# Will this change to a Trainium2 kernel pass its check?

The kernel runs 3 model parts in a row (starcoder3, gmlpb, pe) on the 8 cores of one Trainium2 chip. It is written with Tile and Bass and kept as a source tree under src/, which a build step joins into one file. The check builds it, runs it in the instruction-level simulator with the race detector on, and compares the outputs with a reference. The source before the change passes.

## The change

~~~diff
--- a/src/common/setup.py
+++ b/src/common/setup.py
@@ -1,7 +1,7 @@
 from src.common import consts
 from src.common.flip import flip
 from src.common.kern import BF16, F32
-from src.common.order import section
+from src.common.order import Ring, section
 NAMES = (("ident", 128), ("ones", 128), ("causal", 128), ("window", 128), ("half_turn", 128), ("pair_turn", 128), ("wide", 256), ("pick", 256))
 def place(k, offset):
     at = k.mem.place
@@ -42,10 +42,15 @@
 def table(k, function):
     with section(k, f"table_{function}"):
         k.ACT.mark(k.act.activation(k.mem["scratch"][:, 0:1], k.mem["minus_half"][:, 0:1], function))
+def idle(k, n, banks):
+    bank = banks.take(k.PE)
+    for i in range(n):
+        moving = k.mem["ident"][:, 0:1].to_broadcast([128, 512])
+        last = k.pe.matmul(k.bank(bank), k.mem["ident"][:], moving, start=True, stop=True)
+    banks.free(k.PE.mark(last))
 def warm(k, n, name, bank=7):
     with section(k, f"warm_{name}"):
-        for i in range(n):
-            moving = k.mem["ident"][:, 0:1].to_broadcast([128, 512])
-            last = k.pe.matmul(k.bank(bank), k.mem["ident"][:], moving, start=True, stop=True)
-        k.over(k.PE.mark(last), bank)
+        banks = Ring([bank])
+        idle(k, n, banks)
+        banks.over(k)
 
--- a/src/pe/attend.py
+++ b/src/pe/attend.py
@@ -2,6 +2,7 @@
 from src.common.attention import Attention, Tile
 from src.common.order import Ring
 from src.common.parts import Parts
+from src.common.setup import idle
 from src.common.weave import run as run_woven
 from src.common.weave import weave
 from src.pe.config import COLS, DIM, HEADS, P, TILES, TOKENS
@@ -29,7 +30,9 @@
         parts.group(f"pe_part{t}{j}", m[f"pe_part{t}{j}"][:], pairs, mixed[t])
     def pieces(i):
         t, one = divmod(i - HEADS - 2, HEADS)
-        others = [lambda mixed, work=extra.pop(0): work(banks)] if extra else []
+        others = [lambda mixed: idle(k, 2, banks)]
+        if extra:
+            others.insert(0, lambda mixed, work=extra.pop(0): work(banks))
         return others + ([lambda mixed: project(t, one, mixed)] if 0 <= t < TILES else [])
     def mixed_out(t):
         return m["pe_mix"][:, P * t : P * t + P], k.bank(OUT)[:, 0:P]
--- a/src/pe/layer.py
+++ b/src/pe/layer.py
@@ -3,7 +3,7 @@
 from src.common.order import Ring, section
 from src.common.parts import Parts
 from src.common.root import LastOutput, Output
-from src.common.setup import table
+from src.common.setup import idle, table, warm
 from src.gmlpb import rows
 from src.pe import attend, enter, loads, mlp, owned, qkv
 from src.pe.config import COLS, TILES
@@ -46,11 +46,13 @@
         owned.base(k, 0, lambda cols: m["gm_y"][0:48, :])
         k.rest.fill("pe_parts")
         with section(k, "pe_mid"):
-            sums, turns = Ring([0, 1]), Ring([2, 3])
+            sums, turns, spare = Ring([0, 1]), Ring([2, 3]), Ring([4])
             ready = owned.collect_attention(k, sums)
+            idle(k, 8, spare)
             owned.norm(k, ready, turns)
             sums.over(k)
             turns.over(k)
+            spare.over(k)
         table(k, ACT.Gelu_apprx_tanh)
         meet.gather_turned(m["pe_h2"][:], m["pe_h2_own"])
         owned.base(k, 1, lambda cols: m["pe_x4"][:, cols])
@@ -66,6 +68,7 @@
         send_parts(k, meet, [(t, j) for j in range(COLS) for t in range(TILES)])
         for one in high:
             one.write()
+        warm(k, 6, "end")
         for j in range(COLS):
             with section(k, f"pe_end{j}"):
                 k.over(owned.collect_piece(k, j, m[f"pe_y{j}"][:], Ring([j])), f"pe_y{j}")
~~~

## Review

The change adds dummy matmuls through a new idle helper in src/common/setup.py, in src/pe/attend.py and in src/pe/layer.py. This look is to find how the helper's Ring, take, free and over are defined in src/common/order.py and what each orders.

~~~text
$ cat -n src/common/order.py | sed -n '1,80p'
1	from contextlib import contextmanager
2	class Line:
3	    def __init__(self, k, engine, name):
4	        self.k, self.engine, self.count = k, engine, 0
5	        self.sem = k.tc.alloc_semaphore(name)
6	    def mark(self, instruction):
7	        instruction.then_inc(self.sem, 1)
8	        self.count += 1
9	        return self, self.count, self.k.section_id
10	    def wait(self, *points):
11	        for point in points:
12	            if isinstance(point, list):
13	                self.wait(*point)
14	            elif point and point[2] == self.k.section_id:
15	                self.engine.wait_ge(point[0].sem, point[1])
16	    def wait_own(self):
17	        self.engine.wait_ge(self.sem, self.count)
18	class Ring:
19	    def __init__(self, buffers):
20	        self.buffers, self.credit, self.turn, self.at = list(buffers), [None] * len(buffers), 0, 0
21	    def take(self, writer):
22	        self.at = self.turn % len(self.buffers)
23	        self.turn += 1
24	        writer.wait(self.credit[self.at])
25	        return self.buffers[self.at]
26	    def free(self, points, at=None):
27	        self.credit[self.at if at is None else at] = points
28	    def over(self, k):
29	        for name, points in zip(self.buffers, self.credit):
30	            if points:
31	                k.over(points, name)
32	@contextmanager
33	def section(k, name):
34	    k.section_id += 1
35	    for line in k.lines:
36	        line.count = 0
37	    k.touched, k.listed, k.users, done = {}, {}, {}, {}
38	    with k.tc.tile_critical(name=name, done=done):
39	        yield
40	        unnamed = set(k.users) - {tensor[:].tensor.name for tensor in k.touched.values()}
41	        assert not unnamed, f"{unnamed} not named in the section: Tile would wait for everything"
42	        for name, tensor in k.touched.items():
43	            points = k.listed.get(name) or k.ends(tensor)
44	            for point in points:
45	                done.setdefault((point[0].sem, point[1]), []).append(tensor[:])
46	        for line in k.lines:
47	            if line.count:
48	                done.setdefault((line.sem, line.count), [])
49	    k.touched = k.listed = None
~~~

Ring.take waits on the credit of the next slot, Ring.free writes the credit of the slot taken last unless at is given (lines 21 to 27), and Ring.over names only slots holding points. This look is to find who takes and frees banks in src/pe/attend.py, and in which order.

~~~text
$ cat -n src/pe/attend.py | sed -n '1,70p'
1	from src.common.arena import BANKS
2	from src.common.attention import Attention, Tile
3	from src.common.order import Ring
4	from src.common.parts import Parts
5	from src.common.weave import run as run_woven
6	from src.common.weave import weave
7	from src.pe.config import COLS, DIM, HEADS, P, TILES, TOKENS
8	OUT = BANKS["mixed"]
9	def query_tile(k, t, head):
10	    m, dims, bank = k.mem, slice(DIM * head, DIM * head + DIM), OUT
11	    return Tile(
12	        query=lambda: m["pe_q"][dims, P * t : P * t + P],
13	        keys=lambda: m["pe_k"][dims, :],
14	        masks=[],
15	        value=lambda j: m["pe_v"][:, j, dims],
16	        n=TILES,
17	        out=lambda: k.bank(bank)[dims, 0:P],
18	        bank=bank,
19	        last=head == HEADS - 1,
20	    )
21	def run(k, extra):
22	    m = k.mem
23	    weights, turned = Ring([f"pe_p{i}" for i in range(3)]), Ring([f"pe_pT{i}" for i in range(3)])
24	    att, banks = Attention(k, Ring(BANKS["scores"]), weights, turned, Ring(BANKS["turned"]), m["small"]), Ring(BANKS["beside"])
25	    parts = Parts(k, banks)
26	    def project(t, j, mixed):
27	        cols = slice(512 * j, 512 * j + 512)
28	        pairs = [(m["pe_mix"][:, P * t : P * t + P], m["pe_wo"][:, 0, cols])]
29	        parts.group(f"pe_part{t}{j}", m[f"pe_part{t}{j}"][:], pairs, mixed[t])
30	    def pieces(i):
31	        t, one = divmod(i - HEADS - 2, HEADS)
32	        others = [lambda mixed, work=extra.pop(0): work(banks)] if extra else []
33	        return others + ([lambda mixed: project(t, one, mixed)] if 0 <= t < TILES else [])
34	    def mixed_out(t):
35	        return m["pe_mix"][:, P * t : P * t + P], k.bank(OUT)[:, 0:P]
36	    def everything():
37	        steps = [query_tile(k, t, head) for t in range(TILES) for head in range(HEADS)]
38	        mixed = yield from weave(k, att, steps, HEADS, mixed_out, pieces)
39	        for i in range(len(steps) + 2, HEADS * (TILES + 1) + 2):
40	            for piece in pieces(i):
41	                piece(mixed)
42	        yield
43	    run_woven(k, "pe_att", att, banks, HEADS * TILES + 3, everything(), "pe_mix")
44	    assert COLS == HEADS and TOKENS == P * TILES
~~~

This look is to find which sections, banks and tables surround the new idle and warm lines in src/pe/layer.py.

~~~text
$ cat -n src/pe/layer.py | sed -n '1,80p'
1	from src.common.exchange import meeting
2	from src.common.kern import ACT
3	from src.common.order import Ring, section
4	from src.common.parts import Parts
5	from src.common.root import LastOutput, Output
6	from src.common.setup import table
7	from src.gmlpb import rows
8	from src.pe import attend, enter, loads, mlp, owned, qkv
9	from src.pe.config import COLS, TILES
10	def early_loads(k):
11	    k.stream.send([loads.tables(k), loads.w_qkv(k), loads.weights(k, "o")])
12	def late_loads(k):
13	    k.stream.send([loads.repeated(k, "pe_scales", ("ls_a", "ls_m")), loads.repeated(k, "pe_bias", ("b_o", "b_down"))])
14	    k.stream.send([loads.weights(k, "down"), loads.weights(k, "up")])
15	def send_parts(k, meet, pieces):
16	    for t, j in pieces:
17	        meet.scatter_rows(k.mem[f"pe_recv{t}{j}"][:], k.mem[f"pe_part{t}{j}"][:])
18	def run(k, before):
19	    m = k.mem
20	    y1 = Output(k, "y1", lambda t: m["gm_y"][16 * t : 16 * t + 16, :], 512, k.outs[1][:, :], range(4))
21	    halves = [m[f"pe_out{j}"] for j in range(COLS)]
22	    y2 = LastOutput(k, halves, lambda t, cols: m[f"pe_y{cols.start // 512}"][16 * t : 16 * t + 16, :], k.outs[2], range(TILES))
23	    with meeting(k, [m["pe_h"][:], y1.all[:]]) as meet:
24	        rows.collect(k, 1, "gm_y")
25	        k.rest.fill("pe_norm")
26	        enter.stats(k)
27	        enter.norm(k)
28	        meet.gather_turned(m["pe_h"][:], m["pe_h_own"])
29	        y1.send(meet)
30	    for one in (*before, y1):
31	        one.write()
32	    k.rest.fill("pe_h")
33	    late_loads(k)
34	    qkv.run(k)
35	    table(k, ACT.Exp)
36	    owned.scale(k, 0)
37	    k.rest.fill("pe_qkv")
38	    recv = [m[f"pe_recv{t}{j}"][:] for t in range(TILES) for j in range(COLS)]
39	    high = [k.rest.output(range(2)), k.rest.output(range(2, 5))]
40	    with meeting(k, recv + [m["pe_h2"][:], high[0].all[:], *k.rest.buffers(range(3, 5))], refills=False) as meet:
41	        k.rest.send(meet, range(3, 5))
42	        owned.scale(k, 1)
43	        attend.run(k, k.rest.pieces(3))
44	        send_parts(k, meet, [(t, j) for t in range(TILES) for j in range(COLS)])
45	        high[0].send(meet)
46	        owned.base(k, 0, lambda cols: m["gm_y"][0:48, :])
47	        k.rest.fill("pe_parts")
48	        with section(k, "pe_mid"):
49	            sums, turns = Ring([0, 1]), Ring([2, 3])
50	            ready = owned.collect_attention(k, sums)
51	            owned.norm(k, ready, turns)
52	            sums.over(k)
53	            turns.over(k)
54	        table(k, ACT.Gelu_apprx_tanh)
55	        meet.gather_turned(m["pe_h2"][:], m["pe_h2_own"])
56	        owned.base(k, 1, lambda cols: m["pe_x4"][:, cols])
57	        k.rest.fill("pe_h2")
58	    with meeting(k, recv + [high[1].all[:]] + [half[:] for half in halves], refills=False) as meet:
59	        high[1].send(meet)
60	        with section(k, "pe_mlp"):
61	            banks, parts = Ring([0, 1, 2, 3]), Parts(k, Ring([4, 5, 6, 7]))
62	            ready = mlp.up(k, banks)
63	            mlp.down(k, parts, ready[-1])
64	            banks.over(k)
65	            parts.banks.over(k)
66	        send_parts(k, meet, [(t, j) for j in range(COLS) for t in range(TILES)])
67	        for one in high:
68	            one.write()
69	        for j in range(COLS):
70	            with section(k, f"pe_end{j}"):
71	                k.over(owned.collect_piece(k, j, m[f"pe_y{j}"][:], Ring([j])), f"pe_y{j}")
72	            y2.send(meet, j)
73	    for j in range(COLS):
74	        y2.write(j)
~~~

The diff adds idle at every pieces(i), taking from Ring(BANKS["beside"]) that project and the rest work share, and Ring([4]) in pe_mid. Hazards: a bank shared by two live groups, a free on the wrong slot, a PE order block. How does src/common/weave.py place pieces between attention steps?

~~~text
$ cat -n src/common/weave.py | sed -n '1,60p'
1	from src.common.order import section
2	def weave(k, att, steps, heads, mixed_out, pieces, act_turns=lambda i: i % 3 == 2):
3	    mixed, n = {}, len(steps)
4	    for i in range(n + 2):
5	        work = list(pieces(i))
6	        for following in ([steps[0]] if i == 0 else []) + steps[i + 1 : i + 2]:
7	            att.begin(following)
8	        if i < n:
9	            att.middle(steps[i])
10	        for piece in work[: len(work) // 2]:
11	            piece(mixed)
12	        if 0 < i <= n:
13	            att.turn(steps[i - 1], act_turns(i))
14	        for piece in work[len(work) // 2 :]:
15	            piece(mixed)
16	        if i > 1:
17	            before = steps[i - 2]
18	            done = att.product(before)
19	            if before.last:
20	                u = (i - 2) // heads
21	                out, psum = mixed_out(u)
22	                k.ACT.wait(done)
23	                mixed[u] = att.out_credit[before.bank] = k.ACT.mark(k.act.copy(out, psum))
24	        yield i
25	    return mixed
26	def run(k, name, att, banks, iterations, it, mix):
27	    with section(k, name):
28	        for _ in range(iterations):
29	            next(it)
30	        att.over()
31	        banks.over(k)
32	        ends = [(line, line.count, k.section_id) for line in (k.PE, k.ACT) if line.count]
33	        k.over(ends, mix, *(bank for bank in att.outs if bank in k.touched))
~~~

Idle takes from a Ring that Parts also uses, so a slot freed by the wrong holder is one hazard. How does src/common/parts.py take, evict and free its bank?

~~~text
$ cat -n src/common/parts.py | sed -n '1,60p'
1	class Parts:
2	    def __init__(self, k, banks, engines=("act", "dve")):
3	        self.k, self.banks, self.turn, self.last = k, banks, 0, {}
4	        self.evacuate_by(engines)
5	    def evacuate_by(self, engines):
6	        k = self.k
7	        lines = {"act": (k.ACT, k.act.copy), "dve": (k.DVE, k.dve.tensor_copy)}
8	        self.engines = [lines[name] for name in engines]
9	    def group(self, name, out, pairs, ready=None):
10	        k = self.k
11	        bank = self.banks.take(k.PE)
12	        k.PE.wait(ready)
13	        psum = k.bank(bank)[0 : out.shape[0], :]
14	        for i, (w, m) in enumerate(pairs):
15	            product = k.pe.matmul(psum, w, m, start=i == 0, stop=i == len(pairs) - 1)
16	        product = k.PE.mark(product)
17	        line, copy = self.engines[self.turn % len(self.engines)]
18	        self.turn += 1
19	        line.wait(product)
20	        done = line.mark(copy(out, psum))
21	        self.banks.free(done)
22	        self.last.setdefault(name, {})[line] = done
23	        k.over(list(self.last[name].values()), name)
24	        return done
~~~

src/pe/attend.py names its banks through BANKS from src/common/arena.py, so two tiles on one bank is a hazard. Which bank numbers do scores, turned, beside and mixed hold?

~~~text
$ cat -n src/common/arena.py | sed -n '1,80p'
1	import math
2	from concourse import mybir
3	from src.stages import WHEN
4	SLAB = 207 * 1024
5	BANKS = {
6	    "scores": (0, 1),
7	    "turned": (2, 3),
8	    "mixed": 4,
9	    "beside": (5, 6, 7),
10	    "first_norm": (0, 1, 2, 3, 4),
11	    "queries": (2, 3, 4, 5, 6, 7),
12	    "rotation": (0, 1),
13	    "turn_a": (1, 2, 3),
14	    "hidden": (0, 1, 2, 3, 4, 5),
15	    "sums_b": (6, 7),
16	    "turn_b": (0, 1, 6, 7),
17	    "low": (4, 5, 6),
18	    "rest": (6, 7),
19	}
20	class Placed:
21	    def __init__(self, name, handle, touch):
22	        self.name, self.handle, self.touch, self.shape = name, handle, touch, handle.shape
23	    def __getitem__(self, key):
24	        self.touch(self.name, self.handle)
25	        return self.handle[key]
26	class Arena:
27	    def __init__(self, nc, touch):
28	        self.nc, self.touch = nc, touch
29	        self.base = -(-nc.sbuf_base // 32) * 32
30	        nc.alloc_sbuf_tensor("arena", [128, SLAB], mybir.dt.uint8)
31	        self.placed, self.tensors = [], {}
32	    def place(self, name, shape, dtype, offset, life):
33	        size, life = math.prod(shape[1:]) * mybir.dt.size(dtype), (WHEN[life[0]], WHEN[life[1]])
34	        assert offset % 32 == 0 and offset + size <= SLAB, (name, offset, size)
35	        for other, at, length, lives in self.placed:
36	            apart = at + length <= offset or offset + size <= at or lives[1] < life[0] or life[1] < lives[0]
37	            assert apart, f"{name} {offset, size, life} meets {other} {at, length, lives}"
38	        self.placed.append((name, offset, size, life))
39	        handle = self.nc.alloc_sbuf_tensor_at(name, list(shape), dtype, offset=self.base + offset)
40	        self.tensors[name] = Placed(name, handle, self.touch)
41	    def __getitem__(self, name):
42	        return self.tensors[name]
~~~

The lines show weave driving an Attention object whose score, turned and mixed banks lie beside the idle bank, so PE order is a hazard. Where does src/common/attention.py wait on PE, ACT and DVE points around its matmuls?

~~~text
$ cat -n src/common/attention.py | sed -n '1,80p'
1	from src.common.flip import flip
2	from src.common.softmax import exponent, scale_rows
3	class Tile:
4	    def __init__(self, query, keys, masks, value, n, out, bank, last, written=lambda: None):
5	        self.query, self.keys, self.masks, self.value, self.n = query, keys, masks, value, n
6	        self.out, self.bank, self.last, self.written = out, bank, last, written
7	class Attention:
8	    def __init__(self, k, scores, weights, turned, banks, small):
9	        self.k, self.scores, self.weights, self.turned, self.banks, self.small = k, scores, weights, turned, banks, small
10	        self.count, self.out_credit, self.last = 0, {}, {}
11	        self.outs = set()
12	    def begin(self, tile):
13	        k, width, keys = self.k, 128 * tile.n, tile.keys()
14	        scores = k.bank(self.scores.take(k.PE))[:, 0:width]
15	        view = scores if len(keys.shape) == 2 else scores.rearrange("q (t c p) -> q t c p", c=8, p=16)
16	        k.PE.wait(tile.written())
17	        last = k.pe.matmul(view, tile.query(), keys, start=True, stop=not tile.masks)
18	        for i, (at, mask) in enumerate(tile.masks):
19	            cols = scores[:, 128 * at : 128 * at + 128]
20	            last = k.pe.matmul(cols, k.mem["ident"][:], k.mem[mask][:], start=False, stop=i == len(tile.masks) - 1)
21	        tile.slot, at = self.count % len(self.weights.buffers), 2 * (self.count % 8)
22	        self.count += 1
23	        top, tile.total = self.small[:, at : at + 1], lambda: self.small[:, at + 1 : at + 2]
24	        free = self.weights.credit[tile.slot]
25	        tile.exp = exponent(k, self.p(tile), scores, top, tile.total(), k.PE.mark(last), free)
26	        self.scores.free(tile.exp)
27	        self.last[self.weights.buffers[tile.slot]] = tile.exp
28	    def p(self, tile):
29	        return self.k.mem[self.weights.buffers[tile.slot]][:, 0 : 128 * tile.n]
30	    def middle(self, tile):
31	        tile.scaled = scale_rows(self.k, self.p(tile), tile.total(), tile.exp)
32	        self.last[self.weights.buffers[tile.slot]] = tile.scaled
33	    def turn(self, tile, on_act):
34	        k, p = self.k, self.p(tile)
35	        bank = self.banks.take(k.PE)
36	        k.PE.wait(tile.scaled)
37	        blocks = [p[:, 128 * j : 128 * j + 128] for j in range(tile.n)]
38	        view, turned = flip(k, bank, blocks, k.mem["ident"][:], 128)
39	        self.weights.credit[tile.slot] = self.last[self.weights.buffers[tile.slot]] = turned
40	        line, copy = (k.ACT, k.act.copy) if on_act else (k.DVE, k.dve.tensor_copy)
41	        tile.turned = self.turned.take(line)
42	        tile.turned_at = self.turned.at
43	        line.wait(turned)
44	        tile.ready = line.mark(copy(self.pT(tile), view))
45	        self.banks.free(tile.ready)
46	        self.last[tile.turned] = tile.ready
47	    def pT(self, tile):
48	        return self.k.mem[tile.turned][:, 0 : 128 * tile.n].rearrange("p (n w) -> p n w", w=128)
49	    def product(self, tile):
50	        k, pT = self.k, self.pT(tile)
51	        k.PE.wait(tile.ready, self.out_credit.get(tile.bank))
52	        self.outs.add(tile.bank)
53	        for j in range(tile.n):
54	            last = k.pe.matmul(tile.out(), tile.value(j), pT[:, j, :], start=j == 0, stop=j == tile.n - 1)
55	        tile.done = k.PE.mark(last)
56	        self.turned.credit[tile.turned_at] = self.last[tile.turned] = tile.done
57	        return tile.done
58	    def over(self):
59	        self.scores.over(self.k)
60	        self.banks.over(self.k)
61	        for name, point in self.last.items():
62	            self.k.over(point, name)
~~~

In weave a piece's place depends on the length of work, and Parts.group frees through self.at, so a bank held across two pieces is the open hazard for Ring BANKS["beside"]. Which files define or use rest.pieces, warm, and Ring free or take calls?

~~~text
$ grep -rnE 'def pieces|\.pieces\(|warm\(|\.free\(|\.take\(|\.turn_at|\.rest\b.*=|\.at\b|\.credit\b|\.evacuate_by|idle' src
src/starcoder3/down.py:24:    m, rows, cols, bank = k.mem, chunk.rows, slice(512 * j, 512 * j + 512), banks.take(k.PE)
src/starcoder3/down.py:30:    banks.free(point)
src/starcoder3/config.py:19:        self.at = slice(first, first + n)
src/starcoder3/layer.py:31:        warm(k, 28, "start")
src/starcoder3/layer.py:65:        woven.parts.evacuate_by(("act",))
src/starcoder3/q.py:23:        self.begun.append((head, c, self.raws.at, point))
src/starcoder3/q.py:50:                banks.free(self.start(head, B, point), at=head)
src/starcoder3/rest.py:42:    def pieces(self, n):
src/starcoder3/attend.py:38:    def pieces(self, i):
src/starcoder3/residual.py:11:    m, rows, cols, bank = k.mem, chunk.rows, slice(512 * j, 512 * j + 512), banks.take(k.PE)
src/starcoder3/residual.py:15:    banks.free(k.DVE.mark(k.dve.tensor_tensor(x1[:, cols], psum, x1[:, cols], OP.add)))
src/pe/owned.py:22:    m, bank, cols = k.mem, banks.take(k.PE), slice(512 * j, 512 * j + 512)
src/pe/owned.py:26:    banks.free(point)
src/pe/layer.py:40:    with meeting(k, recv + [m["pe_h2"][:], high[0].all[:], *k.rest.buffers(range(3, 5))], refills=False) as meet:
src/pe/layer.py:43:        attend.run(k, k.rest.pieces(3))
src/pe/mlp.py:7:        bank = banks.take(k.PE)
src/pe/mlp.py:16:        banks.free(points[-1])
src/pe/attend.py:30:    def pieces(i):
src/pe/qkv.py:24:            begun.append((name, raw, raws.at, point))
src/pe/qkv.py:27:                value = m[raws.take(k.ACT)]
src/schedule.py:21:    k.rest = Rest(k, GAPS)
src/common/flip.py:22:    rows, bank = own.shape[-1], banks.take(k.PE)
src/common/flip.py:28:    banks.free(read)
src/common/parts.py:4:        self.evacuate_by(engines)
src/common/parts.py:11:        bank = self.banks.take(k.PE)
src/common/parts.py:21:        self.banks.free(done)
src/common/order.py:20:        self.buffers, self.credit, self.turn, self.at = list(buffers), [None] * len(buffers), 0, 0
src/common/order.py:22:        self.at = self.turn % len(self.buffers)
src/common/order.py:24:        writer.wait(self.credit[self.at])
src/common/order.py:25:        return self.buffers[self.at]
src/common/order.py:27:        self.credit[self.at if at is None else at] = points
src/common/order.py:29:        for name, points in zip(self.buffers, self.credit):
src/common/setup.py:45:def warm(k, n, name, bank=7):
src/common/rope.py:7:        raw = k.mem[self.raws.take(k.ACT)][:, 0 : psum.shape[-1]]
src/common/rope.py:12:        bank = k.bank(self.banks.take(k.PE))[:, 0:n]
src/common/rope.py:22:        self.banks.free(free)
src/common/rope.py:25:            self.raws.free([turned, free], at)
src/common/vectors.py:4:        self.k, self.at, self.used = k, {}, [0, 0]
src/common/vectors.py:11:            self.at[name] = (page, first, n)
src/common/vectors.py:18:            self.at[name] = (page, self.used[page], len(blocks))
(52 lines in all)
~~~

The grep points to src/starcoder3/rest.py line 42 for pieces. This read is to find whether one piece of the rest work takes a bank of the shared ring and frees it in another piece.

~~~text
$ cat -n src/starcoder3/rest.py | sed -n '1,70p'
1	from src.common.arena import BANKS
2	from src.common.order import Ring, section
3	from src.common.parts import Parts
4	from src.common.root import Output
5	from src.starcoder3 import down
6	from src.starcoder3.config import A, B, COLS, TILES
7	PIECES = COLS - 1
8	class Rest:
9	    def __init__(self, k, gaps):
10	        self.k, self.gaps, self.made, self.sent, self.summed, self.turn = k, gaps, 0, 0, 0, 0
11	    def fill(self, gap):
12	        n = self.gaps[gap]
13	        if not n:
14	            return
15	        k, groups = self.k, range(self.made, min(self.made + n, PIECES * TILES))
16	        if not groups:
17	            return self.sums(n)
18	        self.turn += 1
19	        with section(k, f"sc_rest{self.turn}"):
20	            parts = Parts(k, Ring(BANKS["rest"]), ("act",))
21	            for g in groups:
22	                down.group(k, parts, g // PIECES, 1 + g % PIECES)
23	            parts.banks.over(k)
24	        self.made = groups.stop
25	    def buffers(self, tiles):
26	        return [self.k.mem[f"sc_high_recv{t}"][:] for t in tiles]
27	    def send(self, meet, tiles):
28	        assert tiles.stop * PIECES <= self.made
29	        down.send(self.k, meet, "high", tiles)
30	        self.sent = tiles.stop
31	    def sums(self, n):
32	        k, last = self.k, PIECES if self.sent < TILES else 2 * PIECES
33	        steps = range(self.summed, min(self.summed + n, last))
34	        if not steps or self.sent < A.n:
35	            return
36	        with section(k, f"sc_sums{self.summed}"):
37	            banks = Ring(BANKS["rest"])
38	            for i in steps:
39	                down.high_rows(k, (A, B)[i // PIECES], 1 + i % PIECES, banks)
40	            banks.over(k)
41	        self.summed = steps.stop
42	    def pieces(self, n):
43	        steps = range(self.summed, self.summed + n)
44	        self.summed = steps.stop
45	        return [lambda banks, i=i: down.high_rows(self.k, (A, B)[i // PIECES], 1 + i % PIECES, banks) for i in steps]
46	    def output(self, tiles):
47	        k = self.k
48	        chunk = A if tiles.start < B.first else B
49	        def rows(t):
50	            first = 16 * (t - chunk.first)
51	            return k.mem[f"sc_x1{chunk.name}"][first : first + 16, :]
52	        out = k.outs[0][128 * tiles.start : 128 * tiles.stop, 512:]
53	        return Output(k, f"y0_high{tiles.start}", rows, 512 * COLS, out, tiles, 512)
~~~

The grep points to src/starcoder3/down.py line 24 for a take from a bank ring. This read is to find whether down.py marks and frees the bank in the same call that takes it.

~~~text
$ cat -n src/starcoder3/down.py | sed -n '1,50p'
1	from src.common.collect import add_parts, shifted
2	from src.common.kern import OP
3	from src.starcoder3.config import A, B, CHUNKS, COLS, P, ROWS, UP_BLOCKS
4	def group(k, parts, t, j, ready=None):
5	    m, chunk = k.mem, A if t < B.first else B
6	    hid, at = m[f"sc_hid{chunk.name}"], P * (t - chunk.first)
7	    pairs = [(hid[:, b, at : at + P], m[f"sc_wdown{b}"][:, 512 * j : 512 * j + 512]) for b in range(UP_BLOCKS)]
8	    if j == 0:
9	        parts.group(f"sc_low_part{t}", m[f"sc_low_part{t}"][:], pairs, ready)
10	    else:
11	        out = m[f"sc_high_part{t}"][:, 512 * (j - 1) : 512 * j]
12	        parts.group(f"sc_high_part{t}", out, pairs, ready)
13	def send(k, meet, which, tiles):
14	    for t in tiles:
15	        meet.scatter_rows(k.mem[f"sc_{which}_recv{t}"][:], k.mem[f"sc_{which}_part{t}"][:])
16	def low_rows(k, bank):
17	    m, cols = k.mem, slice(0, 512)
18	    received = [m[f"sc_low_recv{t}"][:] for t in range(5)]
19	    residual = [(shifted(k, c.rows, 16 * c.first, ROWS), m[f"sc_x1{c.name}"][:, cols]) for c in CHUNKS]
20	    psum, summed = add_parts(k, bank, received, ROWS, residual)
21	    k.DVE.wait(summed)
22	    return k.DVE.mark(k.dve.tensor_copy(m["sc_y0"][:], psum))
23	def high_rows(k, chunk, j, banks):
24	    m, rows, cols, bank = k.mem, chunk.rows, slice(512 * j, 512 * j + 512), banks.take(k.PE)
25	    x1 = m[f"sc_x1{chunk.name}"]
26	    received = [m[f"sc_high_recv{t}"][:, 512 * (j - 1) : 512 * j] for t in chunk.tiles]
27	    psum, summed = add_parts(k, bank, received, rows, [])
28	    k.DVE.wait(summed)
29	    point = k.DVE.mark(k.dve.tensor_tensor(x1[:, cols], psum, x1[:, cols], OP.add))
30	    banks.free(point)
31	    return point
32	assert COLS == 6
~~~

The rest pieces take and free inside down.high_rows, lines 24 to 30, and Parts.group does the same. The idle piece also moves the rest work ahead of att.turn in iterations 1 and 2 (iteration 0 has no turn), so DVE and ACT order inside exponent and scale_rows is a hazard. Which waits do their lines in src/common/softmax.py hold?

~~~text
$ grep -rnE . src/common/softmax.py
1:from src.common.kern import ACT, AX, OP
2:def exponent(k, out, scores, top, total, ready, free):
3:    k.DVE.wait(ready)
4:    peak = k.DVE.mark(k.dve.tensor_reduce(top, scores, AX.X, OP.max, negate=True))
5:    k.ACT.wait(peak, free)
6:    return k.ACT.mark(k.act.activation(out, scores, ACT.Exp, bias=top, scale=1.0, accum_out=total))
7:def scale_rows(k, out, total, ready):
8:    k.DVE.wait(ready)
9:    k.DVE.mark(k.dve.reciprocal(total, total))
10:    k.DVE.wait_own()
11:    return k.DVE.mark(k.dve.tensor_scalar(out, out, total, None, OP.mult))
~~~

The softmax lines wait on passed points or on DVE's own count, not on PE counts by number. Does the changed kernel pass the check?

## Verdict

1. The change adds dummy matmuls, the last of each group marked: two per iteration in pe_att on BANKS["beside"], eight in pe_mid on bank 4, six in warm_end on bank 7.
2. Shared banks: arena.py lines 6 to 9 keep 5, 6, 7 apart from scores, turned and mixed. In pe_mid, sums holds 0 and 1, turns 2 and 3, so bank 4 is free.
3. Wrong free: Ring.free uses the slot taken last unless at is given. Parts.group (parts.py 11 to 21) and high_rows (down.py 24 to 30) take and free within one call, so no idle falls between.
4. Lost wait: idle's take makes PE wait for the credit of that bank, if there is one (a copy, an add or an earlier idle's PE mark); the next taker waits for idle's PE mark, which follows that wait.
5. Counts: Line.wait uses returned points (order.py lines 6 to 15).
6. Blocking: idle moves rest work before att.turn in iterations 1 and 2. Each wait still names an earlier point in program order; softmax.py and attention.py show no opposite order, so no cycle.
7. Between sections: weave.py line 33 lists bank 4, Ring.over lists bank 7 after pe_mlp, and spare.over lists bank 4.
8. The weightiest risk, a bank held across pieces, is closed by step 3. A pass is likely; the collective's library code was not read.

Forecast: passes.

## The check

~~~text
tile_stack_starcoder3_gmlpb_pe.py: 50 modules, 1943 lines
Relative error of output 0 in the simulator: 5.286e-03
Relative error of output 1 in the simulator: 7.848e-03
Relative error of output 2 in the simulator: 8.344e-03
1 passed
~~~

## What the pass rests on

The changed kernel passed, with output errors of 5.286e-03, 7.848e-03 and 8.344e-03. Safety rests likely most on the wait inside banks.take in idle, which keeps dummy matmuls off a bank whose sum is still unread. Does the check fail when idle rotates the ring without that wait?

In idle, banks.take makes PE wait for the credit of the bank, if there is one: a DVE add, a copy on ACT or DVE, or an earlier idle's PE mark. Without it, in pe_att, the fourth take (bank 5, iteration 1) follows the first rest sum on bank 5. PE has by then waited for exp of tile 0 and scaled of tile 0, and DVE issues that scaling before the add of the sum in iteration 0. Nothing then orders the read of bank 5 by the add before the idle matmul's write, so the race detector should stop the run there.

~~~diff
--- a/src/common/setup.py
+++ b/src/common/setup.py
@@ -43,7 +43,9 @@
     with section(k, f"table_{function}"):
         k.ACT.mark(k.act.activation(k.mem["scratch"][:, 0:1], k.mem["minus_half"][:, 0:1], function))
 def idle(k, n, banks):
-    bank = banks.take(k.PE)
+    banks.at = banks.turn % len(banks.buffers)
+    banks.turn += 1
+    bank = banks.buffers[banks.at]
     for i in range(n):
         moving = k.mem["ident"][:, 0:1].to_broadcast([128, 512])
         last = k.pe.matmul(k.bank(bank), k.mem["ident"][:], moving, start=True, stop=True)
~~~

Data race: the build should succeed, and the race detector should raise RaceCondition in pe_att on a PSUM bank of 5 to 7, likely bank5, between an idle matmul's write on PE and the DVE read of a rest sum.

~~~text
tile_stack_starcoder3_gmlpb_pe.py: 50 modules, 1945 lines
E   concourse.bass_interp.WorkerRaceCondition: Worker process crashed during simulation: 1 (exit code 1), 2 (exit code 1), 3 (exit code 1), 4 (exit code 1), 5 (exit code 1), 6 (exit code 1), 7 (exit code 1), 8 (exit code 1)
E   Worker 1 raised bass_rust.PsumBankConflict: PSUM bank conflict (core 0): DVE READ(bank5) and the earlier PE WRITE(bank5) both use PSUM bank 5, partitions 0-31, and nothing orders them: the earlier instruction is PE instruction #1402 and engine DVE is only synchronized with PE instructions through #1393. Two engines may not access one 2048-byte PSUM bank within the same 32-partition quadrant at the same time, reads included and whether or not their bytes overlap (here partitions 0-127 on PE and 0-31 on DVE): the bank is one single-ported RAM per partition and the hardware does not arbitrate. On trn2 the NEFF runs to completion and NRT reports TRAINIUM_NC_ERROR_TYPE_PSUM_COLLISION (NRT_EXEC_COMPLETED_WITH_ERR, code 1004), a colliding read can return corrupted data and a colliding Activation or DVE write is mostly dropped; measured for every pairing of a PE write, an Activation read or write and a DVE read or write in one block, clean across quadrants and across banks. Order the two with a semaphore wait, or put them on different banks. (neuron-cc's scheduler fences such pairs, in a
E   Prior Instruction I-4623 :  PE Matmult out=[dt.float32@bank5_set:[[512, 128], [1, 512]]] in=[dt.bfloat16@timed_kernel/ident_96_set:[[128, 128], [0, 512]], dt.bfloat16@timed_kernel/ident_96_set:[[128, 128], [1, 128]]] start_tensor_calc=True stop_tensor_calc=True tile_size=(128, 128) tile_position=(0, 0)  layer=timed_kernel
E   Current Instruction I-4600 : DVE TensorTensor wait:S[pe_line]>=253 out=[dt.bfloat16@timed_kernel/sc_x1A_151_set+1536:[[3072, 32], [1, 512]]] in=[dt.float32@bank5_set:[[512, 32], [1, 512]], dt.bfloat16@timed_kernel/sc_x1A_151_set+1536:[[3072, 32], [1, 512]]] op=AluOpType.add  update:S[dve_line]++1 layer=timed_kernel
E   Prior WRITE AP: PhysicalAccessPattern(ap=[[512, 128], [1, 512]], offset=0, dtype=dt.float32, dynamic_ap_info=None, memref='bank5', memsetref='bank5_set', shape_register=None, bass_ap=None)
E   Current READ AP: PhysicalAccessPattern(ap=[[512, 32], [1, 512]], offset=0, dtype=dt.float32, dynamic_ap_info=None, memref='bank5', memsetref='bank5_set', shape_register=None, bass_ap=None)
E   Prior Instruction Traceback:
E     File "test_sim_stack_starcoder3_gmlpb_pe.py", line 1161, in test_tile_stack_starcoder3_gmlpb_pe
E       _rtest()
E     File "test_sim_stack_starcoder3_gmlpb_pe.py", line 867, in test_tile_stack_starcoder3_gmlpb_pe
E       _ret = tile_stack_starcoder3_gmlpb_pe_kernel(tc, ins, outs)
E     File "src/main.py:7, in tile_stack_starcoder3_gmlpb_pe_kernel
E       schedule__run(common_kern__Kern(tc, ins, outs))
E     File "src/schedule.py:17, in schedule__run
E       schedule__program(k)
E     File "src/schedule.py:28, in schedule__program
E       pe_layer__run(k, [low])
E     File "src/pe/layer.py:43, in pe_layer__run
E       pe_attend__run(k, k.rest.pieces(3))
E     File "src/pe/attend.py:46, in pe_attend__run
E       common_weave__run(k, "pe_att", att, banks, pe_config__HEADS * pe_config__TILES + 3, everything(), "pe_mix")
E     File "src/common/weave.py:29, in common_weave__run
E       next(it)
E     File "src/pe/attend.py:41, in everything
E       mixed = yield from common_weave__weave(k, att, steps, pe_config__HEADS, mixed_out, pieces)
E     File "src/common/weave.py:15, in common_weave__weave
E       piece(mixed)
E     File "src/pe/attend.py:33, in <lambda>
E       others = [lambda mixed: common_setup__idle(k, 2, banks)]
E     File "src/common/setup.py:51, in common_setup__idle
E       last = k.pe.matmul(k.bank(bank), k.mem["ident"][:], moving, start=True, stop=True)
E     File "src/common/kern.py:18, in call
E       return method(*args, **kwargs)
E   Current Instruction Traceback:
E     File "test_sim_stack_starcoder3_gmlpb_pe.py", line 1161, in test_tile_stack_starcoder3_gmlpb_pe
E       _rtest()
E     File "test_sim_stack_starcoder3_gmlpb_pe.py", line 867, in test_tile_stack_starcoder3_gmlpb_pe
E       _ret = tile_stack_starcoder3_gmlpb_pe_kernel(tc, ins, outs)
E     File "src/main.py:7, in tile_stack_starcoder3_gmlpb_pe_kernel
E       schedule__run(common_kern__Kern(tc, ins, outs))
...
E       point = k.DVE.mark(k.dve.tensor_tensor(x1[:, cols], psum, x1[:, cols], common_kern__OP.add))
E     File "src/common/kern.py:18, in call
E       return method(*args, **kwargs)
E   (The other workers' errors are in this exception's `raised`, and on stderr.)
1 failed
~~~

## Why

In `src/common/setup.py`, `idle` takes its bank through `Ring.take`, which makes PE wait for the credit stored for that slot, if any. In `pe_att` the ring holds banks 5, 6 and 7 and is shared with `high_rows` and `Parts.group`. With this wait the kernel passed. With the ring rotating without it, worker 1 raised `PsumBankConflict` on bank 5: nothing ordered an idle matmul's write on PE and the read by the DVE add of a rest sum. The runs do not isolate the dummy matmuls of `pe_mid` or `warm_end`.

In these runs, `pe_att` held where each taker of the shared bank ring had PE wait for the slot's stored credit, if any, and failed where idle matmuls skipped that wait.

Read before the verdict: src/common/order.py:1-80, src/pe/attend.py:1-70, src/pe/layer.py:1-80, src/common/weave.py:1-60, src/common/parts.py:1-60, src/common/arena.py:1-80, src/common/attention.py:1-80, src/starcoder3/rest.py:1-70, src/starcoder3/down.py:1-50.
